# Will this change to a Trainium2 kernel pass its check?

The kernel runs 3 model parts in a row (whispe, codegen350, persimmon) on the 8 cores of one Trainium2 chip. It is written with Tile and Bass and kept as a source tree under src/, which a build step joins into one file. The check builds it, runs it in the instruction-level simulator with the race detector on, and compares the outputs with a reference. The source before the change passes.

## The change

~~~diff
--- a/src/codegen350/mlp.py
+++ b/src/codegen350/mlp.py
@@ -1,5 +1,5 @@
 from src.common.arena import Banks
-from src.common.env import ACT, BF16, P, RANKS
+from src.common.env import ACT, BF16, F32, P, RANKS
 from src.common.mlp import Partial, hidden, total
 from src.codegen350 import config as C
 def _cols(b):
@@ -21,12 +21,11 @@
         x.scatter(x.inbox.parts[self.b][:], self.part[:].rearrange("p s f -> p (s f)"))
 def finish(env, st, y0, b, bank):
     own = slice(b * C.BLOCK, (b + 1) * C.BLOCK)
-    ps, sums = env.arena.norm_bank(bank, "c_sum")
-    total(env, ps, env.exchange.inbox.parts[b][:].rearrange("p r (k i) -> p r k i", i=C.BLOCK), env.consts.ident, [y0[:, :, own]])
+    ps = env.arena.bank(bank, [P, C.KT, C.BLOCK], F32, "c_sum")
+    total(env, ps[:], env.exchange.inbox.parts[b][:].rearrange("p r (k i) -> p r k i", i=C.BLOCK), env.consts.ident, [y0[:, :, own]])
     for ct in range(C.KT):
         env.bias.onto_features("c.b_down", ps[:, ct, :], ct, True)
-    env.nc.vector.tensor_copy(st.y1[:, :, own], ps)
-    return sums
+    env.nc.vector.tensor_copy(st.y1[:, :, own], ps[:])
 def rows_out(env, st, bank):
     nc, y1 = env.nc, env.exchange.inbox.y1
     ps = env.arena.bank(bank, [C.OWN, C.DIM], BF16, "c_rows")
--- a/src/codegen350/norm_in.py
+++ b/src/codegen350/norm_in.py
@@ -1,7 +1,12 @@
+from src.common.env import F32, P
 from src.common.norms import norm_columns
 from src.codegen350 import config as C
-def norm_in(env, st, pool, y0, b, sums):
-    x = y0[:, :, b * C.BLOCK : (b + 1) * C.BLOCK]
-    yield from norm_columns(env, pool, sums, st.h_own[:, b, :, :], x, x, C.EPS)
-    env.exchange.gather(env.exchange.inbox.h[b][:].rearrange("p r k i -> p r (k i)"), st.h_own[:, b, :, :].rearrange("p k i -> p (k i)"))
+def norm_in(env, st, pool, y0, bank):
+    x = y0[:, :, : C.OWN]
+    sums = env.arena.bank(bank, [P, 2, C.OWN], F32, "c_ln")
+    def sent(first):
+        b, box = first // C.BLOCK, env.exchange.inbox
+        env.exchange.gather(box.h[b][:].rearrange("p r k i -> p r (k i)"), st.h_own[:, b, :, :].rearrange("p k i -> p (k i)"))
+    outs = {b * C.BLOCK: st.h_own[:, b, :, :] for b in (1, 0)}
+    yield from norm_columns(env, pool, sums, outs, x, x, C.EPS, sent)
 
--- a/src/codegen350/setup.py
+++ b/src/codegen350/setup.py
@@ -28,7 +28,7 @@
     sec.issue(depth=3)
 def turn(env, st, const, pool):
     nc = env.nc
-    st.cols = turn_rows(env, const, env.arena.bank(7, [P, 128], BF16, "cols"), st.rows, st.spans, "c")
+    st.cols = turn_rows(env, const, env.arena.bank(3, [P, 128], BF16, "cols"), st.rows, st.spans, "c")
     for (name, rows), rest in zip(st.tables.items(), (1.0, 0.0)):
         wide = pool.tile([P, C.TT, P], BF16, name="table_wide", bufs=1)
         nc.gpsimd.memset(wide[:], rest)
@@ -36,7 +36,7 @@
             pair = wide[:, :, h * C.HEAD_DIM : h * C.HEAD_DIM + C.ROTATED].rearrange("p t (j two) -> p t j two", two=2)
             for two in range(2):
                 nc.gpsimd.tensor_copy(pair[:, :, :, two], rows[:])
-        turned = env.arena.bank(7, [P, C.TT, P], BF16, "table")
+        turned = env.arena.bank(3, [P, C.TT, P], BF16, "table")
         for t in range(C.TT):
             nc.tensor.transpose(turned[:, t, :], wide[:, t, :], env.consts.ident[:])
         table = const.tile([P, C.TOKENS], BF16, name=f"c_{name}")
@@ -44,7 +44,7 @@
         setattr(st, name, table)
     st.swap = make_pair_swap(env, const, env.consts.ident, C.HEADS_HERE, C.HEAD_DIM, C.ROTATED)
 def fold(env, st, const):
-    ps = env.arena.bank(7, [P, 3 + C.HT], F32, "fold")
+    ps = env.arena.bank(3, [P, 3 + C.HT], F32, "fold")
     fold_bias(env, ps[:, :3], st.w_kqv, st.cols.exact("b_a"))
     fold_bias(env, ps[:, 3:], st.w_up, st.cols.exact("b_a"))
     st.bias = const.tile([P, 3 + C.HT], F32, name="c_bias")
--- a/src/common/arena.py
+++ b/src/common/arena.py
@@ -14,13 +14,13 @@
 _W3 = _row(_end(_W2), ("p.w_up", 32768), ("p.w_down", 32768))
 _HID = _row(0, *[(f"w.hid{b}", 2048) for b in BLOCKS])
 _P_ACT = _row(_W1["w.w_o"][0], ("p.hid", 4096), ("p.xn_own", 512), ("p.twice", 1024))
-_IN = _row(_end(_W3), *[(f"in.mix{b}", 512) for b in BLOCKS], *[(f"in.h{b}", 4096) for b in BLOCKS], *[(f"in.parts{b}", 4096) for b in BLOCKS], ("in.cols", 1024))
+_IN = _row(_end(_W3), ("in.mix0", 1024), ("in.mix1", 512), *[(f"in.h{b}", 4096) for b in BLOCKS], *[(f"in.parts{b}", 4096) for b in BLOCKS], ("in.cols", 1024))
 _FRONT = _row(_end(_IN), *[(f"w.x{t}", 2048) for t in range(6)], ("w.q", 1536), ("w.k", 1536), ("w.v", 1536), ("w.h", 12288))
 _SOFT = _row(_end(_IN), *[(f"w.p{i}", 1536) for i in BLOCKS], *[(f"w.pt{i}", 1536) for i in BLOCKS])
 _C_ACT = _row(_end(_IN), ("c.h_own", 1024), ("c.q", 1024), ("c.k", 1024), ("c.v", 1024), ("c.mix", 1024), ("c.hid", 4096),
               *[(f"c.p{i}", 1024) for i in range(2)], *[(f"c.pt{i}", 1024) for i in range(2)], ("c.y1", 1024))
 _PART = _row(_FRONT["w.h"][0], ("part0", 4096), ("part1", 4096), ("w.rows", 2048), ("c.rows", 2048))
-_BACK = _row(_end(_FRONT), *[(f"w.mix{b}", 512) for b in BLOCKS], ("w.x1", 3072), *[(f"w.h2_own{b}", 512) for b in BLOCKS], ("w.y0", 1536), ("w.own", 2048))
+_BACK = _row(_end(_FRONT), ("w.mix0", 1024), ("w.mix1", 512), ("w.x1", 3072), *[(f"w.h2_own{b}", 512) for b in BLOCKS], ("w.y0", 1536), ("w.own", 2048))
 _P_BACK = _row(_end(_FRONT), ("p.x_flat", 1024), ("p.y2", 1024), ("p.pos0", 1024), ("p.pos1", 1024))
 PLAN = {**_W1, **_W2, **_W3, **_HID, **_P_ACT, **_IN, **_FRONT, **_SOFT, **_C_ACT, **_PART, **_BACK, **_P_BACK}
 class Arena:
@@ -36,9 +36,6 @@
         return self.sbuf.tile(list(shape), dtype, name=name.replace(".", "_"), offset=at)
     def bank(self, first, shape, dtype, name):
         return self.psum.tile(list(shape), dtype, name=name, tag=f"bank{first}_{name}", offset=first * BANK)
-    def norm_bank(self, first, name):
-        both = self.bank(first, [128, 320], FLOAT32, name)
-        return both[:, :256].rearrange("p (k i) -> p k i", k=8), both[:, 256:].rearrange("p (j i) -> p j i", j=2)
 class Banks:
     def __init__(self, arena, firsts, name):
         self.arena, self.firsts, self.name, self.n = arena, firsts, name, 0
--- a/src/common/exchange.py
+++ b/src/common/exchange.py
@@ -5,7 +5,7 @@
 class Inbox:
     def __init__(self, env):
         a, nc = env.arena, env.nc
-        self.mix = [a.place(f"in.mix{b}", [P, RANKS, 32], BF16) for b in range(3)]
+        self.mix = [a.place(f"in.mix{g}", [P, RANKS, n], BF16) for g, n in enumerate((64, 32))]
         self.h = [a.place(f"in.h{b}", [P, RANKS, 8, 32], BF16) for b in range(3)]
         self.parts = [a.place(f"in.parts{b}", [P, RANKS, 256], BF16) for b in range(3)]
         self.cols = a.place("in.cols", [P, RANKS, 2, 32], BF16)
--- a/src/common/mlp.py
+++ b/src/common/mlp.py
@@ -34,8 +34,8 @@
             nc.scalar.copy(dst, src)
         else:
             nc.vector.tensor_copy(dst, src)
-def total(env, ps, parts, ident, more=()):
+def total(env, ps, parts, ident, more=(), start=True):
     terms = [parts[:, r, :] for r in range(8)] + list(more)
     for n, term in enumerate(terms):
-        env.nc.tensor.matmul(ps, ident[:], term, start=n == 0, stop=False, skip_group_check=True)
+        env.nc.tensor.matmul(ps, ident[:], term, start=start and n == 0, stop=False, skip_group_check=True)
 
--- a/src/common/norms.py
+++ b/src/common/norms.py
@@ -14,7 +14,7 @@
         env.nc.scalar.activation(out, turned, ACT.Identity, bias=bias, scale=gain)
     else:
         env.nc.vector.tensor_scalar(out, turned, gain, bias, op0=ALU.mult, op1=ALU.add)
-def norm_columns(env, pool, sums, out, x, x_bf16, eps):
+def norm_columns(env, pool, sums, outs, x, x_bf16, eps, sent):
     nc = env.nc
     _, tiles, n = x.shape
     dim = tiles * P
@@ -22,13 +22,17 @@
     for t in range(tiles):
         nc.tensor.matmul(sums[:, 0, :], env.consts.ones[:], x_bf16[:, t, :], start=t == 0, stop=t == tiles - 1)
     yield
-    c = pool.tile(wide, F32, name="lc_c")
+    c = pool.tile(wide, F32, name="lc_c", bufs=1)
     nc.vector.scalar_tensor_tensor(c[:], sums[:, 0, :].unsqueeze(1).broadcast_to(wide), -1.0 / dim, x, op0=ALU.mult, op1=ALU.add)
-    sq = pool.tile(wide, BF16, name="lc_sq")
+    sq = pool.tile(wide, BF16, name="lc_sq", bufs=1)
     nc.scalar.activation(sq[:], c[:], ACT.Square)
     for t in range(tiles):
         nc.tensor.matmul(sums[:, 1, :], env.consts.ones[:], sq[:, t, :], start=t == 0, stop=t == tiles - 1)
     yield
     h = rsqrt(env, pool, sums[:, 1, :], 1.0 / dim, eps)
-    nc.vector.scalar_tensor_tensor(out, c[:], -2.0, h[:].unsqueeze(1).broadcast_to(wide), op0=ALU.mult, op1=ALU.mult)
+    for first, out in outs.items():
+        part = slice(first, first + out.shape[2])
+        scale = h[:, part].unsqueeze(1).broadcast_to(list(out.shape))
+        nc.vector.scalar_tensor_tensor(out, c[:, :, part], -2.0, scale, op0=ALU.mult, op1=ALU.mult)
+        sent(first)
 
--- a/src/common/rsqrt.py
+++ b/src/common/rsqrt.py
@@ -4,8 +4,8 @@
 def rsqrt(env, pool, total, scale, eps):
     nc = env.nc
     shape = list(total.shape)
-    v, g, h, t = (pool.tile(shape, F32, name=f"rs_{n}") for n in "vght")
-    bits = pool.tile(shape, U32, name="rs_bits")
+    v, g, h, t = (pool.tile(shape, F32, name=f"rs_{n}", bufs=1) for n in "vght")
+    bits = pool.tile(shape, U32, name="rs_bits", bufs=1)
     nc.vector.tensor_scalar(v[:], total, scale, eps, op0=ALU.mult, op1=ALU.add)
     nc.vector.tensor_single_scalar(bits[:], v[:].bitcast(U32), 1, op=ALU.logical_shift_right)
     nc.vector.tensor_scalar(bits[:], bits[:], -1.0, float(MAGIC), op0=ALU.mult, op1=ALU.add)
--- a/src/persimmon/norm_in.py
+++ b/src/persimmon/norm_in.py
@@ -1,6 +1,8 @@
+from src.common.env import F32, P
 from src.common.norms import norm_columns
 from src.persimmon import config as C
-def norm_in(env, st, pool, y1, sums):
-    yield from norm_columns(env, pool, sums, st.xn_own[:], y1, y1, C.EPS)
-    env.exchange.gather(env.exchange.inbox.h[2][:].rearrange("p r k i -> p r (k i)"), st.xn_own[:].rearrange("p k i -> p (k i)"))
+def norm_in(env, st, pool, y1, bank):
+    sums = env.arena.bank(bank, [P, 2, C.BLOCK], F32, "p_ln")
+    send = lambda _: env.exchange.gather(env.exchange.inbox.h[2][:].rearrange("p r k i -> p r (k i)"), st.xn_own[:].rearrange("p k i -> p (k i)"))
+    yield from norm_columns(env, pool, sums, {0: st.xn_own[:]}, y1, y1, C.EPS, send)
 
--- a/src/persimmon/setup.py
+++ b/src/persimmon/setup.py
@@ -19,9 +19,9 @@
         setattr(st, n, sec.weight(f"p.{n}", w(n), 16 if n == "w_up" else 8))
     sec.issue(depth=2)
 def turn(env, st, const):
-    st.cols = turn_rows(env, const, env.arena.bank(7, [P, 128], BF16, "cols"), st.rows, st.spans, "p")
+    st.cols = turn_rows(env, const, env.arena.bank(3, [P, 128], BF16, "cols"), st.rows, st.spans, "p")
 def fold(env, st, const):
-    ps = env.arena.bank(7, [P, C.HT], F32, "fold")
+    ps = env.arena.bank(3, [P, C.HT], F32, "fold")
     fold_bias(env, ps, st.w_up, st.cols.exact("b_m"))
     st.b_up = const.tile([P, C.HT], F32, name="p_b_up")
     env.nc.vector.tensor_tensor(st.b_up[:], ps[:], st.cols.col("b_up"), op=ALU.add)
--- a/src/schedule.py
+++ b/src/schedule.py
@@ -65,7 +65,7 @@
     warm(env, 3)
     norm.affine(2)
     project.turned("k", 2)
-    att = w_attention.attention(env, w, pool, (1, 0, 2))
+    att = w_attention.attention(env, w, pool, (2, 3, 0, 1, 4, 5))
     play(att)
     project.values(2)
     project.turned("q", 2)
@@ -73,49 +73,52 @@
 def whispe_attention(env, const, pool, w, att):
     fold = w_setup.fold(env, w, const)
     play((att, 2), fold)
-    for _ in range(5):
+    for _ in range(8):
         play(att, fold)
-    merge = w_merge.merge(env, w, pool, 1)
-    play(att, fold, merge, att, merge, att, merge, (att, 2))
     merge = w_merge.merge(env, w, pool, 0)
-    play(fold, merge, att, merge, att, merge)
+    play(merge, (att, 2), merge, att, merge, att, merge)
     drain(att, fold)
 def whispe_mlp(env, const, pool, w, c, p):
-    weave(chain(w_mlp.up(env, w, 1), w_mlp.down(env, w, 1, part(env, 0))), w_merge.merge(env, w, pool, 2), first=1)
+    warm = env.consts.warm
+    merge = w_merge.merge(env, w, pool, 1)
+    play(merge)
     c_setup.turn(env, c, const, pool)
+    warm(env, 4, 0)
+    fold = c_setup.fold(env, c, const)
+    weave(chain(w_mlp.up(env, w, 1), w_mlp.up(env, w, 0)), merge, every=2)
+    weave(w_mlp.down(env, w, 1, part(env, 0)), fold)
+    weave(w_mlp.down(env, w, 0, part(env, 1)), fold)
     c_setup.place(env, c)
-    fold = c_setup.fold(env, c, const)
-    play(fold)
-    weave(w_mlp.up(env, w, 0), chain(fold))
-    norm = codegen_norm(env, pool, w, c, 1, 6)
-    play((norm, 2))
-    weave(w_mlp.down(env, w, 0, part(env, 1)), norm)
+    finish = w_mlp.Finish(env, w, 0, 6)
+    up = w_mlp.up(env, w, 2)
+    play(up, up)
+    finish.take(1, True)
     p_setup.turn(env, p, const)
-    weave(w_mlp.up(env, w, 2), fold)
+    play(up, up)
+    finish.take(0, False)
+    finish.write()
+    norm = c_norm.norm_in(env, c, pool, w.y0, 7)
+    weave(w_mlp.down(env, w, 2, part(env, 0)), norm)
     drain(fold)
-def codegen_norm(env, pool, w, c, b, bank):
-    sums = w_mlp.finish(env, w, b, bank)
-    yield
-    yield from c_norm.norm_in(env, c, pool, w.y0, b, sums)
 def codegen(env, const, pool, w, c, p):
     project = c_qkv.Project(env, c, pool)
     fold = p_setup.fold(env, p, const)
-    norm = codegen_norm(env, pool, w, c, 0, 7)
-    play((norm, 2))
-    weave(chain(project.run(1), project.queries(1)), norm)
+    drain(project.run(1), project.queries(1))
     weave(c_mlp.up(env, c, 1), fold)
     drain(project.run(0))
     down = [c_mlp.Down(env, c, b, part(env, b)) for b in (0, 1)]
     weave(c_attention.attention(env, c, pool, 1), down[1].mlp())
     drain(down[1].attention())
-    weave(w_mlp.down(env, w, 2, part(env, 0)), fold)
-    sums = c_mlp.finish(env, c, w.y0, 1, 7)
+    drain(fold)
+    last = w_mlp.Finish(env, w, 1, 6)
+    last.take(2, True)
+    last.write()
+    c_mlp.finish(env, c, w.y0, 1, 7)
     p_setup.place(env, p)
     y1 = c.y1[:, :, 32:64]
-    weave(p_norm.norm_in(env, p, pool, y1, sums), project.queries(0))
+    weave(p_norm.norm_in(env, p, pool, y1, 6), project.queries(0))
     p_finish.send_residual(env, p, y1)
-    drain(fold, c_mlp.up(env, c, 0))
-    w_mlp.finish(env, w, 2, 6)
+    drain(c_mlp.up(env, c, 0))
     att = c_attention.attention(env, c, pool, 0)
     play((att, 2))
     weave(p_mlp.up(env, p), att)
--- a/src/whispe/attention.py
+++ b/src/whispe/attention.py
@@ -2,25 +2,26 @@
 from src.common.env import ALU, F32, P
 from src.common.softmax import Pipeline, Unit
 from src.whispe import config as C
-def attention(env, st, pool, blocks):
-    a, nc = env.arena, env.nc
+def attention(env, st, pool, order):
+    a, nc, box = env.arena, env.nc, env.exchange.inbox
     rings = (Ring(a, [f"w.{n}{i}" for i in range(3)]) for n in ("p", "pt"))
-    pipe = Pipeline(env, pool, Banks(a, (0, 2), "w_s"), Banks(a, (4, 5), "w_t"), *rings)
-    units, banks = [], {}
-    for b in blocks:
-        for qt in (2 * b, 2 * b + 1):
-            for h in range(C.HEADS_HERE):
-                units.append(Unit(st.q, st.k, st.v, h, C.HEAD_DIM, qt, C.TOKENS, False, lambda qt=qt: mixed(qt)))
+    pipe = Pipeline(env, pool, Banks(a, (0, 2), "w_s"), Banks(a, (4,), "w_t"), *rings)
+    units, banks, left = [], {}, [4, 2]
+    for qt in order:
+        for h in range(C.HEADS_HERE):
+            units.append(Unit(st.q, st.k, st.v, h, C.HEAD_DIM, qt, C.TOKENS, False, lambda qt=qt: mixed(qt)))
     def mixed(qt):
         if qt not in banks:
             banks[qt] = a.bank(6, [P, P], F32, "w_m")
         return banks[qt]
     def after(u):
-        if u.e.start:
-            b, first = u.qt // 2, u.qt % 2 * 4
-            out, src = st.mix[b][:, first : first + 4, :], mixed(u.qt)[:].rearrange("p (s i) -> p s i", s=4)
-            nc.vector.tensor_scalar(out, src, st.cols.col("b_v"), None, op0=ALU.add)
-            if first:
-                env.exchange.scatter(env.exchange.inbox.mix[b][:], st.mix[b][:].rearrange("p s i -> p (s i)"))
+        if u.e.start == 0:
+            return
+        g, b, first = u.qt // 4, u.qt // 2 % 2, u.qt % 2 * 4
+        out, src = st.mix[g][:, first : first + 4, b * C.BLOCK : (b + 1) * C.BLOCK], mixed(u.qt)[:].rearrange("p (s i) -> p s i", s=4)
+        nc.vector.tensor_scalar(out, src, st.cols.col("b_v"), None, op0=ALU.add)
+        left[g] -= 1
+        if not left[g]:
+            env.exchange.scatter(box.mix[g][:], st.mix[g][:].rearrange("p s i -> p (s i)"))
     return pipe.run(units, after, {-1: 3, 0: 5, 1: 2, 2: 2, **{i: 1 for i in range(3, 12)}})
 
--- a/src/whispe/config.py
+++ b/src/whispe/config.py
@@ -5,6 +5,7 @@
 BLOCK, BLOCKS = 32, 3
 SPAN = 256
 OWN = BLOCK * BLOCKS
+GROUPS = ((0, 64), (64, 96))
 KT = DIM // 128
 HT = HIDDEN // 8 // 128
 TT = TOKENS // 128
--- a/src/whispe/merge.py
+++ b/src/whispe/merge.py
@@ -1,19 +1,27 @@
-from src.common.env import BF16, P
+from src.common.env import BF16, F32, P
 from src.common.norms import norm_columns
 from src.whispe import config as C
-def merge(env, st, pool, b):
+def merge(env, st, pool, g):
     nc, box = env.nc, env.exchange.inbox
-    own = slice(b * C.BLOCK, (b + 1) * C.BLOCK)
-    y, sums = env.arena.norm_bank(7, "w_y")
+    first, last = C.GROUPS[g]
+    own = slice(first, last)
+    y = env.arena.bank(7, [P, C.KT, last - first], F32, "w_y")
     for ct in range(C.KT):
-        cols = slice(ct * P, (ct + 1) * P)
-        nc.tensor.matmul(y[:, ct, :], st.own[:, cols], env.consts.ident[: C.OWN, own], start=True, stop=False, skip_group_check=True)
+        nc.tensor.matmul(y[:, ct, :], st.own[:, ct * P : (ct + 1) * P], env.consts.ident[: C.OWN, own], start=ct == 0, stop=False, skip_group_check=True)
+    for ct in range(C.KT):
         env.bias.onto_features("w.b_o", y[:, ct, :], ct, False)
+    yield
+    for ct in range(C.KT):
         for r in range(C.KT):
-            nc.tensor.matmul(y[:, ct, :], st.w_o[:, r, cols], box.mix[b][:, r, :], start=False, stop=r == C.KT - 1, skip_group_check=True)
-    near = pool.tile([P, C.KT, C.BLOCK], BF16, name="x1_near")
-    nc.vector.tensor_copy(near[:], y)
-    nc.scalar.copy(st.x1[:, :, own], y)
-    yield from norm_columns(env, pool, sums, st.h2_own[b][:], st.x1[:, :, own], near[:], C.EPS)
-    env.exchange.gather(box.h[b][:].rearrange("p r k i -> p r (k i)"), st.h2_own[b][:].rearrange("p k i -> p (k i)"))
+            nc.tensor.matmul(y[:, ct, :], st.w_o[:, r, ct * P : (ct + 1) * P], box.mix[g][:, r, :], start=False, stop=r == C.KT - 1, skip_group_check=True)
+    near = pool.tile([P, C.KT, last - first], BF16, name="x1_near", bufs=1)
+    nc.vector.tensor_copy(near[:], y[:])
+    nc.scalar.copy(st.x1[:, :, own], y[:])
+    sums = env.arena.bank(5, [P, 2, last - first], F32, "w_ln")
+    blocks = {f - first: f // C.BLOCK for f in range(first, last, C.BLOCK)}
+    outs = {f: st.h2_own[b][:] for f, b in reversed(blocks.items())}
+    def sent(f):
+        b = blocks[f]
+        env.exchange.gather(box.h[b][:].rearrange("p r k i -> p r (k i)"), st.h2_own[b][:].rearrange("p k i -> p (k i)"))
+    yield from norm_columns(env, pool, sums, outs, st.x1[:, :, own], near[:], C.EPS, sent)
 
--- a/src/whispe/mlp.py
+++ b/src/whispe/mlp.py
@@ -10,14 +10,20 @@
     terms = [(st.w_down[:, ht, :], st.hid[b][:, ht, :]) for ht in range(C.HT)]
     yield from Partial(env, Banks(env.arena, banks, "w_dn"), part, C.KT, ("dve", "act")).add(terms, True, True)
     env.exchange.scatter(env.exchange.inbox.parts[b][:], part[:].rearrange("p s f -> p (s f)"))
-def finish(env, st, b, bank):
-    own = slice(b * C.BLOCK, (b + 1) * C.BLOCK)
-    ps, sums = env.arena.norm_bank(bank, "w_sum")
-    total(env, ps.rearrange("p k i -> p (k i)"), env.exchange.inbox.parts[b], env.consts.ident)
-    for ct in range(C.KT):
-        env.bias.onto_features("w.b_down", ps[:, ct, :], ct, True)
-    env.nc.vector.tensor_tensor(st.y0[:, :, own], ps, st.x1[:, :, own], op=ALU.add)
-    return sums
+class Finish:
+    def __init__(self, env, st, g, bank):
+        self.env, self.st = env, st
+        self.first, self.last = C.GROUPS[g]
+        self.ps = env.arena.bank(bank, [P, C.KT, self.last - self.first], F32, "w_sum")
+    def take(self, b, start):
+        at = b * C.BLOCK - self.first
+        parts = self.env.exchange.inbox.parts[b][:].rearrange("p r (k i) -> p r k i", i=C.BLOCK)
+        total(self.env, self.ps[:, :, at : at + C.BLOCK], parts, self.env.consts.ident, start=start)
+    def write(self):
+        own = slice(self.first, self.last)
+        for ct in range(C.KT):
+            self.env.bias.onto_features("w.b_down", self.ps[:, ct, :], ct, True)
+        self.env.nc.vector.tensor_tensor(self.st.y0[:, :, own], self.ps[:], self.st.x1[:, :, own], op=ALU.add)
 def rows_out(env, st, bank):
     nc, y0 = env.nc, env.exchange.inbox.y0
     ps = env.arena.bank(bank, [C.OWN, C.DIM], BF16, "w_rows")
--- a/src/whispe/setup.py
+++ b/src/whispe/setup.py
@@ -35,7 +35,7 @@
     st.h = a.place("w.h", [P, C.KT, C.TOKENS], BF16)
     st.q, st.k = (a.place(f"w.{n}", [P, C.TOKENS], BF16) for n in "qk")
     st.v = a.place("w.v", [P, C.TT, P], BF16)
-    st.mix = [a.place(f"w.mix{b}", [P, RANKS, C.BLOCK], BF16) for b in blocks]
+    st.mix = [a.place(f"w.mix{g}", [P, RANKS, b - a0], BF16) for g, (a0, b) in enumerate(C.GROUPS)]
     st.x1 = a.place("w.x1", [P, C.KT, C.OWN], F32)
     st.h2_own = [a.place(f"w.h2_own{b}", [P, C.KT, C.BLOCK], BF16) for b in blocks]
     st.y0 = a.place("w.y0", [P, C.KT, C.OWN], BF16)
~~~

## Review

The diff moves offsets in src/common/arena.py for in.mix and w.mix and moves several tiles to other PSUM banks. Which byte ranges does PLAN give, and how does bank() hand out PSUM memory under one tag per bank and name?

~~~text
$ cat -n src/common/arena.py | sed -n '1,60p'
1	from concourse import mybir
2	BANK, FLOAT32 = 2048, mybir.dt.float32
3	BLOCKS = range(3)
4	def _row(base, *items):
5	    out = {}
6	    for name, size in items:
7	        out[name] = (base, size)
8	        base += size
9	    return out
10	def _end(row):
11	    return max(a + n for a, n in row.values())
12	_W1 = _row(0, ("w.w_k", 2048), ("w.w_q", 2048), ("w.w_v", 2048), ("w.w_o", 16384), ("w.w_up", 8192), ("w.w_down", 8192))
13	_W2 = _row(_end(_W1), ("c.w_kqv", 6144), ("c.w_o", 2048), ("c.w_up", 8192), ("c.w_down", 8192))
14	_W3 = _row(_end(_W2), ("p.w_up", 32768), ("p.w_down", 32768))
15	_HID = _row(0, *[(f"w.hid{b}", 2048) for b in BLOCKS])
16	_P_ACT = _row(_W1["w.w_o"][0], ("p.hid", 4096), ("p.xn_own", 512), ("p.twice", 1024))
17	_IN = _row(_end(_W3), *[(f"in.mix{b}", 512) for b in BLOCKS], *[(f"in.h{b}", 4096) for b in BLOCKS], *[(f"in.parts{b}", 4096) for b in BLOCKS], ("in.cols", 1024))
18	_FRONT = _row(_end(_IN), *[(f"w.x{t}", 2048) for t in range(6)], ("w.q", 1536), ("w.k", 1536), ("w.v", 1536), ("w.h", 12288))
19	_SOFT = _row(_end(_IN), *[(f"w.p{i}", 1536) for i in BLOCKS], *[(f"w.pt{i}", 1536) for i in BLOCKS])
20	_C_ACT = _row(_end(_IN), ("c.h_own", 1024), ("c.q", 1024), ("c.k", 1024), ("c.v", 1024), ("c.mix", 1024), ("c.hid", 4096),
21	              *[(f"c.p{i}", 1024) for i in range(2)], *[(f"c.pt{i}", 1024) for i in range(2)], ("c.y1", 1024))
22	_PART = _row(_FRONT["w.h"][0], ("part0", 4096), ("part1", 4096), ("w.rows", 2048), ("c.rows", 2048))
23	_BACK = _row(_end(_FRONT), *[(f"w.mix{b}", 512) for b in BLOCKS], ("w.x1", 3072), *[(f"w.h2_own{b}", 512) for b in BLOCKS], ("w.y0", 1536), ("w.own", 2048))
24	_P_BACK = _row(_end(_FRONT), ("p.x_flat", 1024), ("p.y2", 1024), ("p.pos0", 1024), ("p.pos1", 1024))
25	PLAN = {**_W1, **_W2, **_W3, **_HID, **_P_ACT, **_IN, **_FRONT, **_SOFT, **_C_ACT, **_PART, **_BACK, **_P_BACK}
26	class Arena:
27	    def __init__(self, env, stack):
28	        self.sbuf = stack.enter_context(env.tc.tile_pool(name="arena", bufs=1))
29	        self.psum = stack.enter_context(env.tc.psum_pool(name="banks", bufs=1))
30	    def place(self, name, shape, dtype):
31	        at, size = PLAN[name]
32	        n = {"bfloat16": 2, "float32": 4}[dtype.name]
33	        for d in shape[1:]:
34	            n *= d
35	        assert n <= size, (name, n, size)
36	        return self.sbuf.tile(list(shape), dtype, name=name.replace(".", "_"), offset=at)
37	    def bank(self, first, shape, dtype, name):
38	        return self.psum.tile(list(shape), dtype, name=name, tag=f"bank{first}_{name}", offset=first * BANK)
39	    def norm_bank(self, first, name):
40	        both = self.bank(first, [128, 320], FLOAT32, name)
41	        return both[:, :256].rearrange("p (k i) -> p k i", k=8), both[:, 256:].rearrange("p (j i) -> p j i", j=2)
42	class Banks:
43	    def __init__(self, arena, firsts, name):
44	        self.arena, self.firsts, self.name, self.n = arena, firsts, name, 0
45	    def next(self):
46	        return self.firsts[self.n % len(self.firsts)]
47	    def take(self, shape, dtype):
48	        first = self.next()
49	        self.n += 1
50	        return self.arena.bank(first, shape, dtype, self.name)
51	class Ring:
52	    def __init__(self, arena, names):
53	        self.arena, self.names, self.n = arena, names, 0
54	    def take(self, shape, dtype):
55	        self.n += 1
56	        return self.arena.place(self.names[(self.n - 1) % len(self.names)], shape, dtype)
~~~

PLAN lays tensors at fixed offsets, with w.hid over w.w_k, w.w_q and w.w_v, and c tiles over w.x0 onward; bank() places by offset, each tile with a name-specific tag, so which tiles live together matters. The diff reorders src/schedule.py: what does the old order of phases look like?

~~~text
$ cat -n src/schedule.py | sed -n '1,80p'
1	from src.codegen350 import attention as c_attention
2	from src.codegen350 import mlp as c_mlp
3	from src.codegen350 import norm_in as c_norm
4	from src.codegen350 import qkv as c_qkv
5	from src.codegen350 import setup as c_setup
6	from src.common.env import BF16, P, RANKS
7	from src.common.exchange import Exchange
8	from src.common.order import chain, drain, play, weave
9	from src.common.stream import Stream
10	from src.common.vectors import BiasRows
11	from src.persimmon import finish as p_finish
12	from src.persimmon import mlp as p_mlp
13	from src.persimmon import norm_in as p_norm
14	from src.persimmon import setup as p_setup
15	from src.whispe import attention as w_attention
16	from src.whispe import merge as w_merge
17	from src.whispe import mlp as w_mlp
18	from src.whispe import norm_in as w_norm
19	from src.whispe import qkv as w_qkv
20	from src.whispe import setup as w_setup
21	def run(env, stack, const, pool):
22	    env.stream, env.bias = Stream(env), BiasRows(env, const, 1024)
23	    w, c, p = w_setup.load(env, const), c_setup.load_small(env, const), p_setup.load_small(env, const)
24	    c_setup.load(env, c)
25	    p_setup.load(env, p)
26	    env.exchange = Exchange(env, stack, 24)
27	    w_setup.place(env, w)
28	    with env.tc.manual_schedule():
29	        env.consts.warm(env, 26)
30	        att = whispe_front(env, const, pool, w)
31	        w_setup.place_hidden(env, w)
32	        whispe_attention(env, const, pool, w, att)
33	        whispe_mlp(env, const, pool, w, c, p)
34	        codegen(env, const, pool, w, c, p)
35	        persimmon(env, w, c, p)
36	def part(env, n):
37	    return env.arena.place(f"part{n % 2}", [P, RANKS, 256], BF16)
38	def whispe_front(env, const, pool, w):
39	    norm, project, warm = w_norm.NormIn(env, w, pool), w_qkv.Project(env, w), env.consts.warm
40	    w_setup.turn_gains(env, w, const)
41	    norm.moments(0)
42	    norm.normalize(0)
43	    norm.moments(1)
44	    norm.normalize(1)
45	    for tt in (2, 3, 4):
46	        norm.moments(tt)
47	    norm.turn(0, 2)
48	    warm(env, 2)
49	    norm.affine(0)
50	    w_setup.turn(env, w, const)
51	    norm.normalize(2)
52	    norm.normalize(3)
53	    norm.moments(5)
54	    project.turned("k", 0)
55	    project.turned("q", 0)
56	    project.values(0)
57	    norm.turn(1, 2)
58	    norm.affine(1)
59	    norm.normalize(4)
60	    norm.normalize(5)
61	    project.turned("k", 1)
62	    project.turned("q", 1)
63	    project.values(1)
64	    norm.turn(2, 2)
65	    warm(env, 3)
66	    norm.affine(2)
67	    project.turned("k", 2)
68	    att = w_attention.attention(env, w, pool, (1, 0, 2))
69	    play(att)
70	    project.values(2)
71	    project.turned("q", 2)
72	    return att
73	def whispe_attention(env, const, pool, w, att):
74	    fold = w_setup.fold(env, w, const)
75	    play((att, 2), fold)
76	    for _ in range(5):
77	        play(att, fold)
78	    merge = w_merge.merge(env, w, pool, 1)
79	    play(att, fold, merge, att, merge, att, merge, (att, 2))
80	    merge = w_merge.merge(env, w, pool, 0)
~~~

The phases stand in a manual schedule region without engines= (line 28), so within it the written order is kept on every engine, and run() builds Exchange with 24 as last argument. The diff cuts three mix scatters to two. How do Exchange's scatter and gather use semaphores, and does anything depend on the number or order of exchanges?

~~~text
$ cat -n src/common/exchange.py | sed -n '1,80p'
1	from concourse import mybir
2	from concourse.libnrt import PhysicalAddress, get_dma_mask_from_physical, logical_to_physical_core_id
3	from src.common.env import BF16, P, RANKS
4	GROUPS = [list(range(RANKS))]
5	class Inbox:
6	    def __init__(self, env):
7	        a, nc = env.arena, env.nc
8	        self.mix = [a.place(f"in.mix{b}", [P, RANKS, 32], BF16) for b in range(3)]
9	        self.h = [a.place(f"in.h{b}", [P, RANKS, 8, 32], BF16) for b in range(3)]
10	        self.parts = [a.place(f"in.parts{b}", [P, RANKS, 256], BF16) for b in range(3)]
11	        self.cols = a.place("in.cols", [P, RANKS, 2, 32], BF16)
12	        self.y0 = nc.dram_tensor("y0_all", [768, 1024], BF16)
13	        self.y1 = nc.dram_tensor("y1_all", [512, 1024], BF16)
14	    def all(self):
15	        return [*self.mix, *self.h, *self.parts, self.cols, self.y0, self.y1]
16	class Exchange:
17	    def __init__(self, env, stack, sems):
18	        self.env, self.inbox, self.used = env, Inbox(env), 0
19	        self.cc = stack.enter_context(env.tc.collective(replica_groups=GROUPS, shared_outs=[t[:] for t in self.inbox.all()], sems=sems))
20	    def _slot(self):
21	        self.used += 1
22	        return self.cc.sems[self.used - 1]
23	    def gather(self, every, mine):
24	        slot = self._slot()
25	        inc = self.cc.remote_dma_broadcast_einops(every, mine, remote_sem=slot, repeat="R p f -> S p R f")
26	        self.cc.wait_inc(slot, inc, acquire=[every])
27	    def scatter(self, every, mine):
28	        slot = self._slot()
29	        inc = self.cc.remote_dma_broadcast_einops(every, mine, remote_sem=slot, rearrange="R p (S f) -> S p R f")
30	        self.cc.wait_inc(slot, inc, acquire=[every])
31	    def to_zero(self, whole, slot_of, mine, store):
32	        sem = self._slot()
33	        for arm in self.arms(mybir.EngineType.Pool):
34	            rank = arm.logical % RANKS
35	            me, zero = (logical_to_physical_core_id(x, arm.node_id_4, trn_type="TRN2") for x in (arm.logical, arm.logical - rank))
36	            to = PhysicalAddress.from_phys(zero)
37	            self.cc.remote_dma(slot_of(rank), mine, remote_sem=sem, pid=to.pnc, routing_id=to.rid, dma_engine_mask=get_dma_mask_from_physical(me, zero))
38	            if rank == 0:
39	                self.cc.wait_inc(sem, arrivals(), acquire=[whole])
40	        for arm in self.arms(mybir.EngineType.SP):
41	            if arm.logical % RANKS == 0:
42	                store()
43	    def arms(self, engine):
44	        return self.env.tc.SwitchCoreId([engine], n=256)
45	def arrivals():
46	    phys = [logical_to_physical_core_id(x, 0, trn_type="TRN2") for x in range(RANKS)]
47	    return sum(bin(get_dma_mask_from_physical(p, phys[0])).count("1") for p in phys)
~~~

Each exchange takes the next semaphore by number, so one fewer leaves one more untaken and gives later exchanges lower numbers. c_setup.fold and p_setup.turn now both place a tile at bank 3. Which lines in src/ place PSUM tiles, on which banks, with which shapes, and where are the fold, play, weave and drain helpers defined?

~~~text
$ grep -rnE 'bank\(|Banks\(|psum|def (weave|play|drain|chain|fold_bias|turn_rows|warm|fold)|norm_bank' src
src/common/arena.py:29:        self.psum = stack.enter_context(env.tc.psum_pool(name="banks", bufs=1))
src/common/arena.py:37:    def bank(self, first, shape, dtype, name):
src/common/arena.py:38:        return self.psum.tile(list(shape), dtype, name=name, tag=f"bank{first}_{name}", offset=first * BANK)
src/common/arena.py:39:    def norm_bank(self, first, name):
src/common/arena.py:40:        both = self.bank(first, [128, 320], FLOAT32, name)
src/common/arena.py:50:        return self.arena.bank(first, shape, dtype, self.name)
src/common/order.py:1:def play(*line):
src/common/order.py:9:def drain(*stages):
src/common/order.py:13:def chain(*stages):
src/common/order.py:23:def weave(main, *others, every=1, first=0):
src/common/consts.py:17:    def warm(self, env, n, bank=7):
src/common/consts.py:18:        ps = env.arena.bank(bank, [P, 512], F32, "warm") if n else None
src/common/vectors.py:21:def turn_rows(env, pool, bank, rows, spans, name):
src/common/fold.py:2:def fold_bias(env, ps, w, bias):
src/common/fold.py:7:def fold_gain(env, w, gain, engine="dve"):
src/common/fold.py:14:def fold_twice(env, w, gain):
src/whispe/norm_in.py:9:        self.banks = Banks(env.arena, range(4), "turn")
src/whispe/mlp.py:8:    return hidden(env, Banks(env.arena, banks, "w_up"), st.w_up, lambda kt: env.exchange.inbox.h[b][:, :, kt, :], C.HT, gelu)
src/whispe/mlp.py:11:    yield from Partial(env, Banks(env.arena, banks, "w_dn"), part, C.KT, ("dve", "act")).add(terms, True, True)
src/whispe/mlp.py:15:    ps, sums = env.arena.norm_bank(bank, "w_sum")
src/whispe/mlp.py:23:    ps = env.arena.bank(bank, [C.OWN, C.DIM], BF16, "w_rows")
src/whispe/setup.py:44:def fold(env, st, const):
src/whispe/setup.py:45:    ps = env.arena.bank(7, [P, C.HT], F32, "fold")
src/whispe/setup.py:56:    st.cols = turn_rows(env, const, env.arena.bank(7, [P, 128], BF16, "cols"), st.rows, st.spans, "w")
src/whispe/merge.py:7:    y, sums = env.arena.norm_bank(7, "w_y")
src/whispe/attention.py:8:    pipe = Pipeline(env, pool, Banks(a, (0, 2), "w_s"), Banks(a, (4, 5), "w_t"), *rings)
src/whispe/attention.py:16:            banks[qt] = a.bank(6, [P, P], F32, "w_m")
src/whispe/qkv.py:7:        self.banks = Banks(env.arena, (4, 5, 6, 7), "qkv")
src/persimmon/mlp.py:11:    return hidden(env, Banks(env.arena, (4, 5, 6), "p_up"), st.w_up[:, : C.KH, :], lambda kt: env.exchange.inbox.h[2][:, :, kt, :], C.HT, square_relu)
src/persimmon/mlp.py:14:    banks = Banks(env.arena, (4, 5, 0, 1), "p_dn")
src/persimmon/setup.py:22:    st.cols = turn_rows(env, const, env.arena.bank(7, [P, 128], BF16, "cols"), st.rows, st.spans, "p")
src/persimmon/setup.py:23:def fold(env, st, const):
src/persimmon/setup.py:24:    ps = env.arena.bank(7, [P, C.HT], F32, "fold")
src/persimmon/finish.py:12:    ps = env.arena.bank(bank, [P, C.COLS], F32, "p_sum")
src/codegen350/mlp.py:10:    return hidden(env, Banks(env.arena, (0, 1), "c_up"), st.w_up, lambda kt: env.exchange.inbox.h[b][:, :, kt, :], C.HT, gelu)
src/codegen350/mlp.py:14:        self.sum = Partial(env, Banks(env.arena, (4, 5, 6, 7), "c_dn"), part, C.KT, ("dve", "act"))
src/codegen350/mlp.py:24:    ps, sums = env.arena.norm_bank(bank, "c_sum")
src/codegen350/mlp.py:32:    ps = env.arena.bank(bank, [C.OWN, C.DIM], BF16, "c_rows")
src/codegen350/setup.py:31:    st.cols = turn_rows(env, const, env.arena.bank(7, [P, 128], BF16, "cols"), st.rows, st.spans, "c")
src/codegen350/setup.py:39:        turned = env.arena.bank(7, [P, C.TT, P], BF16, "table")
(47 lines in all)
~~~

The diff weaves c_setup.fold with whispe's down and then runs p_setup.turn on the same bank 3. When does fold take its bank, and when does it read the bank last?

~~~text
$ cat -n src/codegen350/setup.py | sed -n '1,60p'
1	from src.common.consts import make_pair_swap
2	from src.common.env import ALU, BF16, F32, P
3	from src.common.fold import fold_bias, fold_gain
4	from src.common.vectors import load_rows, turn_rows
5	from src.codegen350 import config as C
6	class State:
7	    pass
8	def load_small(env, const):
9	    st = State()
10	    w = lambda n: env.ins["codegen350_" + n]
11	    sec = env.stream.section("codegen_small")
12	    st.rows, st.spans = load_rows(const, sec, {k: w(k) for k in ("g_a", "b_a", "b_up")}, "c", None)
13	    env.bias.add_load(sec, "c.b_down", w("b_down"), None)
14	    st.tables = {}
15	    for n in ("cos", "sin"):
16	        st.tables[n] = const.tile([P, C.TT, C.ROTATED // 2], BF16, name=f"{n}_rows")
17	        sec.add(st.tables[n], st.tables[n][:], w(n).rearrange("(t p) j -> p t j", p=P), None)
18	    sec.issue()
19	    return st
20	def load(env, st):
21	    w = lambda n: env.ins["codegen350_" + n]
22	    sec = env.stream.section("codegen")
23	    st.w_kqv = env.arena.place("c.w_kqv", [P, C.KT, 3 * P], BF16)
24	    src = lambda n: w(n).rearrange("(t p) n -> p t n", p=P)
25	    sec.group(st.w_kqv, [(st.w_kqv[:, :, n * P : (n + 1) * P], src(f"w_{x}")) for n, x in enumerate("kqv")])
26	    for n, pieces in (("w_up", 4), ("w_o", 1), ("w_down", 4)):
27	        setattr(st, n, sec.weight(f"c.{n}", w(n), pieces))
28	    sec.issue(depth=3)
29	def turn(env, st, const, pool):
30	    nc = env.nc
31	    st.cols = turn_rows(env, const, env.arena.bank(7, [P, 128], BF16, "cols"), st.rows, st.spans, "c")
32	    for (name, rows), rest in zip(st.tables.items(), (1.0, 0.0)):
33	        wide = pool.tile([P, C.TT, P], BF16, name="table_wide", bufs=1)
34	        nc.gpsimd.memset(wide[:], rest)
35	        for h in range(C.HEADS_HERE):
36	            pair = wide[:, :, h * C.HEAD_DIM : h * C.HEAD_DIM + C.ROTATED].rearrange("p t (j two) -> p t j two", two=2)
37	            for two in range(2):
38	                nc.gpsimd.tensor_copy(pair[:, :, :, two], rows[:])
39	        turned = env.arena.bank(7, [P, C.TT, P], BF16, "table")
40	        for t in range(C.TT):
41	            nc.tensor.transpose(turned[:, t, :], wide[:, t, :], env.consts.ident[:])
42	        table = const.tile([P, C.TOKENS], BF16, name=f"c_{name}")
43	        nc.vector.tensor_copy(table[:], turned[:].rearrange("p t q -> p (t q)"))
44	        setattr(st, name, table)
45	    st.swap = make_pair_swap(env, const, env.consts.ident, C.HEADS_HERE, C.HEAD_DIM, C.ROTATED)
46	def fold(env, st, const):
47	    ps = env.arena.bank(7, [P, 3 + C.HT], F32, "fold")
48	    fold_bias(env, ps[:, :3], st.w_kqv, st.cols.exact("b_a"))
49	    fold_bias(env, ps[:, 3:], st.w_up, st.cols.exact("b_a"))
50	    st.bias = const.tile([P, 3 + C.HT], F32, name="c_bias")
51	    env.nc.vector.tensor_copy(st.bias[:, :3], ps[:, :3])
52	    env.nc.vector.tensor_scalar(st.bias[:, 1:2], ps[:, 1:2], C.SCALE, None, op0=ALU.mult)
53	    env.nc.vector.tensor_tensor(st.bias[:, 3:], ps[:, 3:], st.cols.col("b_up"), op=ALU.add)
54	    yield
55	    yield from fold_gain(env, st.w_kqv, st.cols.col("g_a"))
56	    yield from fold_gain(env, st.w_up, st.cols.col("g_a"))
57	def place(env, st):
58	    a = env.arena
59	    st.h_own = a.place("c.h_own", [P, C.BLOCKS, C.KT, C.BLOCK], BF16)
60	    st.q, st.k, st.mix = (a.place(f"c.{n}", [P, C.TOKENS], BF16) for n in ("q", "k", "mix"))
~~~

In c_setup.fold, lines 47-53 take and last read the bank before the first yield at line 54, so its later steps hold no bank. Which banks do whispe's up and down use beside w_sum on bank 6, w_y on 7 and w_ln on 5?

~~~text
$ cat -n src/whispe/mlp.py | sed -n '1,34p'
1	from src.common.arena import Banks
2	from src.common.env import ACT, ALU, BF16, F32, P, RANKS
3	from src.common.mlp import Partial, hidden, total
4	from src.whispe import config as C
5	def up(env, st, b, banks=(0, 1)):
6	    def gelu(t, ps):
7	        env.nc.scalar.activation(st.hid[b][:, t, :], ps, ACT.Gelu_apprx_tanh, bias=st.b_up[:, t : t + 1])
8	    return hidden(env, Banks(env.arena, banks, "w_up"), st.w_up, lambda kt: env.exchange.inbox.h[b][:, :, kt, :], C.HT, gelu)
9	def down(env, st, b, part, banks=(2, 3, 4, 5)):
10	    terms = [(st.w_down[:, ht, :], st.hid[b][:, ht, :]) for ht in range(C.HT)]
11	    yield from Partial(env, Banks(env.arena, banks, "w_dn"), part, C.KT, ("dve", "act")).add(terms, True, True)
12	    env.exchange.scatter(env.exchange.inbox.parts[b][:], part[:].rearrange("p s f -> p (s f)"))
13	def finish(env, st, b, bank):
14	    own = slice(b * C.BLOCK, (b + 1) * C.BLOCK)
15	    ps, sums = env.arena.norm_bank(bank, "w_sum")
16	    total(env, ps.rearrange("p k i -> p (k i)"), env.exchange.inbox.parts[b], env.consts.ident)
17	    for ct in range(C.KT):
18	        env.bias.onto_features("w.b_down", ps[:, ct, :], ct, True)
19	    env.nc.vector.tensor_tensor(st.y0[:, :, own], ps, st.x1[:, :, own], op=ALU.add)
20	    return sums
21	def rows_out(env, st, bank):
22	    nc, y0 = env.nc, env.exchange.inbox.y0
23	    ps = env.arena.bank(bank, [C.OWN, C.DIM], BF16, "w_rows")
24	    for kt in range(C.KT):
25	        nc.tensor.transpose(ps[:, kt * P : (kt + 1) * P], st.y0[:, kt, :], env.consts.ident[:])
26	    rows = env.arena.place("w.rows", [C.OWN, C.DIM], BF16)
27	    nc.scalar.copy(rows[:], ps[:])
28	    by_core = y0[:, :].rearrange("(b r i) n -> r b i n", r=RANKS, i=C.BLOCK)
29	    env.exchange.to_zero(y0[:, :], lambda r: by_core[r], rows[:], lambda: nc.sync.dma_start(env.outs[0][:, :], y0[:, :]))
~~~

whispe's up takes banks 0 and 1 by default, and down banks 2 to 5. The changed merge and Finish.take set start only on a first piece. How does the library or its documents define start for the rest of a PSUM bank?

~~~text
$ grep -rnE 'zero.?region|pending.?zero|start=True|start flag|`start`|start_flag|whole bank|has_written' docs
(library or docs, not printed)
~~~

The diff keeps Pipeline.run and changes its bank list, order and the count of plays before merge. After how many steps does Pipeline finish eight units and call after for them?

~~~text
$ cat -n src/common/softmax.py | sed -n '1,80p'
1	from src.common.env import ACT, ALU, AXIS, BF16, F32, P
2	CHUNK = 512
3	class Unit:
4	    def __init__(self, q, k, v, head, head_dim, qt, keys, causal, out):
5	        self.q, self.k, self.v, self.qt, self.keys, self.causal, self.out = q, k, v, qt, keys, causal, out
6	        self.e = slice(head * head_dim, (head + 1) * head_dim)
7	        self.tiles = keys // P
8	class Pipeline:
9	    def __init__(self, env, pool, scores, turns, p, pt):
10	        self.env, self.pool = env, pool
11	        self.scores, self.turns, self.p, self.pt = scores, turns, p, pt
12	    def score(self, u):
13	        nc, c = self.env.nc, self.env.consts
14	        u.s = self.scores.take([P, u.keys], F32)
15	        for a in range(0, u.keys, CHUNK):
16	            z = min(u.keys, a + CHUNK)
17	            last = u.causal and z == u.keys
18	            nc.tensor.matmul(u.s[:, a:z], u.q[u.e, u.qt * P : (u.qt + 1) * P], u.k[u.e, a:z], start=True, stop=not last, skip_group_check=u.causal)
19	        if u.causal:
20	            nc.tensor.matmul(u.s[:, u.keys - P :], c.ident[:], c.mask[:], start=False, stop=True, skip_group_check=True)
21	    def exp(self, u):
22	        nc = self.env.nc
23	        low, total, inv = (self.pool.tile([P, 1], F32, name=f"sm_{n}", bufs=3) for n in ("low", "sum", "inv"))
24	        nc.vector.reduce_max(low[:], u.s[:], axis=AXIS.X, negate=True)
25	        u.p = self.p.take([P, u.keys], BF16)
26	        nc.scalar.activation(u.p[:], u.s[:], ACT.Exp, bias=low[:], accum_out=total[:])
27	        u.total, u.inv = total, inv
28	    def divide(self, u):
29	        nc = self.env.nc
30	        nc.vector.reciprocal(u.inv[:], u.total[:])
31	        nc.vector.tensor_scalar(u.p[:], u.p[:], u.inv[:], None, op0=ALU.mult)
32	    def turn(self, u):
33	        nc = self.env.nc
34	        turned = self.turns.take([P, u.tiles, P], BF16)
35	        for rt in range(u.tiles):
36	            nc.tensor.transpose(turned[:, rt, :], u.p[:, rt * P : (rt + 1) * P], self.env.consts.ident[:])
37	        u.pt = self.pt.take([P, u.tiles, P], BF16)
38	        nc.scalar.copy(u.pt[:], turned[:])
39	    def mix(self, u):
40	        for rt in range(u.tiles):
41	            self.env.nc.tensor.matmul(u.out()[u.e, :], u.v[:, rt, u.e], u.pt[:, rt, :], start=rt == 0, stop=rt == u.tiles - 1)
42	    def run(self, units, after, warm=None):
43	        n = len(units)
44	        for i in range(-2, n + 1):
45	            if i + 2 < n:
46	                self.score(units[i + 2])
47	            self.env.consts.warm(self.env, (warm or {}).get(i, 0), self.turns.next())
48	            if 0 <= i + 1 < n:
49	                self.exp(units[i + 1])
50	            if 0 <= i < n:
51	                self.divide(units[i])
52	            if 0 <= i - 1:
53	                self.mix(units[i - 1])
54	                after(units[i - 1])
55	            if 0 <= i < n:
56	                self.turn(units[i])
57	            yield i
~~~

Unit j reaches after at step j+4, since i starts at -2: unit 7 at step 11, before merge reads; start=True clears the bits of the 2 KiB bank on the 32-partition quadrants written, here all of them, so start on the first piece suffices for disjoint columns. w_dn uses banks 2 to 5 and fold uses bank 3, which is a hazard; the pool slot sizes and the bias width are open too. Do Partial's yields leave w_dn open on bank 3?

~~~text
$ cat -n src/common/mlp.py | sed -n '1,45p'
1	from src.common.env import F32, P
2	SPAN, BLOCK = 256, 32
3	def hidden(env, banks, w, src, tiles, evacuate):
4	    nc = env.nc
5	    k_tiles = w.shape[1]
6	    for t in range(tiles):
7	        ps = banks.take([P, SPAN], F32)
8	        for kt in range(k_tiles):
9	            nc.tensor.matmul(ps[:], w[:, kt, t * P : (t + 1) * P], src(kt), start=kt == 0, stop=kt == k_tiles - 1)
10	        evacuate(t, ps[:])
11	        yield
12	class Partial:
13	    def __init__(self, env, banks, part, tiles, engines):
14	        self.env, self.part, self.tiles, self.engines = env, part, tiles, engines
15	        self.banks, self.open = banks, {}
16	    def add(self, terms, first, last):
17	        nc = self.env.nc
18	        for pair in range(self.tiles // 2):
19	            ps = self.open.get(pair) or self.banks.take([P, 2, SPAN], F32)
20	            self.open[pair] = ps
21	            for j in range(2):
22	                out = slice((2 * pair + j) * P, (2 * pair + j + 1) * P)
23	                for n, (w, src) in enumerate(terms):
24	                    start = first and n == 0 and j == 0
25	                    nc.tensor.matmul(ps[:, j, :], w[:, out], src, start=start, stop=last and n == len(terms) - 1, skip_group_check=True)
26	            if last:
27	                self._evacuate(pair, ps)
28	            yield
29	    def _evacuate(self, pair, ps):
30	        nc = self.env.nc
31	        dst = self.part[:, :, 2 * pair * BLOCK : (2 * pair + 2) * BLOCK].rearrange("p s (j i) -> p j s i", j=2)
32	        src = ps[:].rearrange("p j (s i) -> p j s i", i=BLOCK)
33	        if self.engines[pair % len(self.engines)] == "act":
34	            nc.scalar.copy(dst, src)
35	        else:
36	            nc.vector.tensor_copy(dst, src)
37	def total(env, ps, parts, ident, more=()):
38	    terms = [parts[:, r, :] for r in range(8)] + list(more)
39	    for n, term in enumerate(terms):
40	        env.nc.tensor.matmul(ps, ident[:], term, start=n == 0, stop=False, skip_group_check=True)
~~~

Partial opens and evacuates each w_dn tile within one step when first and last are True (lines 18-28), so fold at bank 3 falls between complete tiles. For whispe's group 0 the bias now lands on outputs 64 wide. Does onto_features in vectors.py take that width, and how does turn_rows use its bank?

~~~text
$ cat -n src/common/vectors.py | sed -n '1,75p'
1	from src.common.env import BF16, F32, P
2	class Columns:
3	    def __init__(self, tile, exact, spans):
4	        self.tile, self.bf16, self.spans = tile, exact, spans
5	    def col(self, name, t=None):
6	        a, b = self.spans[name]
7	        return self.tile[:, a:b] if t is None else self.tile[:, a + t : a + t + 1]
8	    def exact(self, name):
9	        a, b = self.spans[name]
10	        return self.bf16[:, a:b]
11	def load_rows(pool, section, vectors, name, queue):
12	    spans, at = {}, 0
13	    for key, ap in vectors.items():
14	        n = ap.shape[0] // P
15	        spans[key] = (at, at + n)
16	        at += n
17	    assert at <= P, (name, at)
18	    rows = pool.tile([at, P], BF16, name=f"{name}_rows")
19	    section.group(rows, [(rows[spans[k][0] : spans[k][1], :], ap.rearrange("(n p) -> n p", p=P)) for k, ap in vectors.items()], queue)
20	    return rows, spans
21	def turn_rows(env, pool, bank, rows, spans, name):
22	    at = rows.shape[0]
23	    env.nc.tensor.transpose(bank[:, :at], rows[:], env.consts.ident[:at, :at])
24	    tile, exact = (pool.tile([P, at], d, name=f"{name}_cols{d.name}") for d in (F32, BF16))
25	    env.nc.vector.tensor_copy(tile[:], bank[:, :at])
26	    env.nc.vector.tensor_copy(exact[:], bank[:, :at])
27	    return Columns(tile, exact, spans)
28	class BiasRows:
29	    def __init__(self, env, pool, width):
30	        self.env, self.tile, self.at = env, pool.tile([97, width], BF16, name="bias_rows"), {}
31	    def add_load(self, section, name, ap, queue):
32	        at = self.at[name] = 32 * len(self.at), ap.shape[0]
33	        section.group(self.tile, [(self.tile[at[0] : at[0] + 1, : at[1]], ap.rearrange("(o n) -> o n", o=1))], queue)
34	    def onto_features(self, name, ps, t, stop):
35	        at, _ = self.at[name]
36	        ones = self.env.consts.ones[at : at + 1, : ps.shape[1]]
37	        self.env.nc.tensor.matmul(ps, self.tile[at : at + 1, t * P : (t + 1) * P], ones, start=False, stop=stop, skip_group_check=True)
38	    def onto_tokens(self, name, ps, stop):
39	        at, n = self.at[name]
40	        self.env.nc.tensor.matmul(ps, self.env.consts.ones[at : at + 1, :], self.tile[at : at + 1, :n], start=False, stop=stop, skip_group_check=True)
~~~

Lines 34-37 size the ones row by ps.shape[1], and turn_rows ends its bank at line 26. norm_columns and rsqrt now ask for the same names (lc_c, lc_sq, rs_*) with bufs=1 at widths 64 and 32. Does the library's pool code refuse or resize a tag requested with another shape?

~~~text
$ grep -rnE 'tag.*(shape|size|bytes)|(shape|size|bytes).*\btag\b|same tag|(larger|smaller) (tile|shape)' lib/concourse
(library or docs, not printed)
~~~

The lines at tile_autobufs.py 3958-3973 concern only the floor gate of auto_bufs, where an SBUF tag with several sizes counts with the largest; they do not settle this pool, and nothing printed refuses mixed shapes. Merge, norm and fold are woven at new places. Does weave from src/common/order.py interleave and finish them before up(2) and drain(project.run(1)) rely on their output?

~~~text
$ cat -n src/common/order.py | sed -n '1,45p'
1	def play(*line):
2	    for item in line:
3	        stage, n = item if isinstance(item, tuple) else (item, 1)
4	        for _ in range(n):
5	            if hasattr(stage, "__next__"):
6	                next(stage, None)
7	            else:
8	                stage()
9	def drain(*stages):
10	    for stage in stages:
11	        for _ in stage:
12	            pass
13	def chain(*stages):
14	    for stage in stages:
15	        if hasattr(stage, "__next__"):
16	            yield from stage
17	        else:
18	            made = stage()
19	            if hasattr(made, "__next__"):
20	                yield from made
21	            else:
22	                yield
23	def weave(main, *others, every=1, first=0):
24	    rest = chain(*others)
25	    for n, _ in enumerate(main):
26	        if n >= first and (n - first) % every == every - 1:
27	            next(rest, None)
28	    drain(rest)
~~~

weave drains its other stages at line 28 of src/common/order.py, so merge, fold and norm are complete before the next phase. Open points: the bank list in src/codegen350/qkv.py, whose lines were not printed, beside p_ln on bank 6, and the pool's handling of mixed sizes. Does the changed kernel pass?

## Verdict

1. The change merges whispe blocks 0 and 1 into one 64-wide group, finishes block 1 later and block 2 earlier, and moves the setup banks of codegen350 and persimmon from 7 to 3.
2. Mix data: Pipeline.run calls after for unit j at step j+4 (softmax.py:44-57). With two heads likely, group 0 is sent at step 11; merge reads it after step 13. Group 1 is drained before merge(1) reads it.
3. Bank 3: c fold takes and last reads its bank before its first yield (codegen350/setup.py:47-54). Partial fills and evacuates each w_dn tile before yielding (common/mlp.py:18-28), so neither is open beside the other. turn_rows ends at vectors.py:26. Merge's w_y on bank 7 no longer meets them.
4. PSUM flags: start clears bits for the whole bank on the partition quadrants written, here all of them, so merge and Finish.take(0, False) overwrite first and then add, on disjoint columns. onto_features sizes by width (vectors.py:36).
5. Inboxes: codegen h and parts follow norm data that needs each rank's earlier parts, sent after up and down. Each exchange has its own semaphore (exchange.py:20-22).
6. Placement: mix0 1024 + mix1 512 equals 3 x 512, so later offsets stay.
7. weave drains leftovers (order.py:28).
8. Open: codegen's projection banks beside p_ln on bank 6, persimmon's fold body, and mixed sizes under one pool name. The first weighs most, as a wait cycle; it likely does not fire.

Forecast: passes.

## The check

~~~text
tile_stack_whispe_codegen350_persimmon.py: 32 modules, 1135 lines
Relative error of output 0 in the simulator: 3.471e-03
Relative error of output 1 in the simulator: 5.088e-03
Relative error of output 2 in the simulator: 5.969e-03
1 passed
~~~

## What the pass rests on

The check passed with relative errors of at most 5.969e-03. merge(1) opens w_y on bank 7 before c_setup.turn, which now places cols on bank 3. If both shared bank 7, would the scheduler hold the second tile back until the first is released? Which lines in the scheduler's stub say so?

~~~text
$ grep -rnE 'offset=|overlap|fixed offset|release.*slot|waiting for tile slot' lib/concourse/tile_scheduler_rust.pyi
(nothing)
~~~

The search of the scheduler's stub gave no line. Which lines of tile.py speak of a tile placed at an explicit offset over another live tile, and of the wait that results?

~~~text
$ grep -rnE 'offset.*(overlap|live|release|wait)|overlap.*(tile|offset)|explicit offset' lib/concourse/tile.py
(nothing)
~~~

Neither search gave a line, so those files did not show by these patterns how an overlapping offset is treated. Which pages of docs/ or lines there speak of tiles placed at an offset, of live tiles and of a wait for their release?

~~~text
$ grep -rnE 'offset=.*(tile|pool|overlap)|overlap.*(tile|release)|tile.*overlap|(released|release) (when|by|after)|waiting for tile' docs
(library or docs, not printed)
~~~

The search pointed to docs/trainium-docs/programming-models/02-tile.md, lines 48-61: overlapping offsets are allowed and Tile adds waits for tiles written earlier. What do these lines say of the write of a newer tile on the bytes of an older one?

~~~text
$ cat -n docs/trainium-docs/programming-models/02-tile.md | sed -n '46,62p'
(library or docs, not printed)
~~~

The page's line 48 says that the first write of a tile placed by offset waits for the last use of tiles written earlier on its bytes. With cols back on bank 7 beside the open w_y, does the scheduler stop at the transpose of c_setup.turn?

merge(1) writes w_y on bank 7 at its first step and adds the w_o products and reads it in later steps, after c_setup.turn in the manual order. Bank 3 keeps the cols transpose clear of that live tile. On bank 7 the transpose must wait for the last use of w_y, while the merge matmuls that lead to that use stand behind the transpose in the same PE order. The build should stop with a scheduler deadlock.

~~~diff
--- a/src/codegen350/setup.py
+++ b/src/codegen350/setup.py
@@ -28,7 +28,7 @@
     sec.issue(depth=3)
 def turn(env, st, const, pool):
     nc = env.nc
-    st.cols = turn_rows(env, const, env.arena.bank(3, [P, 128], BF16, "cols"), st.rows, st.spans, "c")
+    st.cols = turn_rows(env, const, env.arena.bank(7, [P, 128], BF16, "cols"), st.rows, st.spans, "c")
     for (name, rows), rest in zip(st.tables.items(), (1.0, 0.0)):
         wide = pool.tile([P, C.TT, P], BF16, name="table_wide", bufs=1)
         nc.gpsimd.memset(wide[:], rest)
~~~

A deadlock at the build from Tile's scheduler is likely: the cols transpose on bank 7 should wait for the release of w_y, whose remaining matmuls come later on PE. The simulator should not run.

~~~text
tile_stack_whispe_codegen350_persimmon.py: 32 modules, 1135 lines
E   concourse.bass_interp.DeadlockException: Deadlock detected!
E   Tile cols_1197 (needed by I-1198, InstMatmult from src/common/vectors.py:23) is waiting for a slot of tag 'bank7_cols' of pool 'banks' (bufs=1); live tiles on the bytes of that tag's free slots: w_y_1180.
E   Tile table_wide_1216 (needed by I-1217, InstMemset from src/codegen350/setup.py:34) is waiting for a slot of tag 'table_wide' (without tag= or offset=, a tile's tag is its name) of pool 'scratch' (bufs=1); all of that tag's slots are held by table_wide_1203.
E   If the tiles on a line above must be live at the same time, raise bufs= for their tag or give some of them another tag.
E   If tiles on the same bytes must be live at the same time, give one of them other bytes, for example with offset= or a larger ring window.
Core 0 deadlocked waiting for tile slot cols_1197 (space=PSUM, bytes=262144, tag=Some("bank7_cols_banks_105")) in I-1198
Core 0 deadlocked waiting for tile slot table_wide_1216 (space=SB, bytes=131072, tag=Some("table_wide_scratch_111")) in I-1217
(cores stuck: [0]; every core's waits and its program are in check.log)
1 failed
~~~

## Why

In the changed src/schedule.py, play(merge) opens w_y on bank 7 for merge(1), and c_setup.turn follows before merge's later steps add the w_o products and read w_y. The change places codegen350's cols on bank 3, off w_y's bytes. With only these cols put back on bank 7 in src/codegen350/setup.py, Tile's scheduler stopped the build with a deadlock: cols_1197 waited for a slot while w_y_1180 was live. That run isolates this choice alone, not the table and fold banks, the mix groups or the exchange order. In these sources, codegen350's cols on bank 7 held before the change, where weave had finished merge before c_setup.turn; with c_setup.turn between merge(1)'s first and later steps, bank 7 failed and bank 3 held.

Read before the verdict: src/common/arena.py:1-60, src/schedule.py:1-80, src/common/exchange.py:1-80, src/codegen350/setup.py:1-60, src/whispe/mlp.py:1-34, src/common/softmax.py:1-80, src/common/mlp.py:1-45, src/common/vectors.py:1-75, src/common/order.py:1-45.
